# Will this change to a Trainium2 kernel pass its check?

The kernel runs 3 model parts in a row (beit, dsv2, gptneo) on the 8 cores of one Trainium2 chip. It is written with Tile and Bass and kept as a source tree under src/, which a build step joins into one file. The check builds it, runs it in the instruction-level simulator with the race detector on, and compares the outputs with a reference. The source before the change passes.

## The change

~~~diff
--- a/src/beit/loads.py
+++ b/src/beit/loads.py
@@ -15,8 +15,4 @@
     for name, row, key in (("bor", t.bor, "b_o"), ("lsr", t.lsr, "ls_a")):
         out["beit." + name] = (row[:], ins["beit_" + key][:].unsqueeze(0), row)
     return out
-def own_rows(t, ins, pid):
-    x = ins["beit_x"][bass.ds(pid * 64, 64), :]
-    for n in range(2):
-        yield t.xown[64 * n:64 * n + 64, :], x[:, 512 * n:512 * n + 512]
 
--- a/src/beit/out_proj.py
+++ b/src/beit/out_proj.py
@@ -1,15 +1,23 @@
+import concourse.bass as bass
 from concourse import mybir
 from src.beit.config import TILES
 from src.common.consts import first_column
 from src.common.norms import inv_root
 from src.common.order import NUMBER
-from src.common.pe import turn
+from src.common.pe import accumulate, turn
 from src.common.sems import RING
 ALU = mybir.AluOpType
 ACT = mybir.ActivationFunctionType
 def spread(nc, arena, c, bank, row, stop=True):
     for n in range(2):
         mm = nc.tensor.matmul(arena.banks[bank][64 * n:64 * n + 64, :], c.ones[0:1, 0:64], row[:, n * 512:(n + 1) * 512], start=True, stop=stop)
+    return mm
+def choose(nc, c, t, pid):
+    nc.vector.memset(t.sel[:], 0.0)
+    return nc.vector.tensor_copy(t.sel[:, bass.ds(pid // 2, 1), :], c.eye[:, bass.ds(pid % 2 * 64, 64)].unsqueeze(1))
+def own_rows(nc, arena, t):
+    for n in range(2):
+        mm = accumulate(nc, arena.banks[5][64 * n:64 * n + 64, :], ((t.sel[:, i, :], t.x[:, i, n * 512:(n + 1) * 512]) for i in range(4)))
     return mm
 def vectors(nc, arena, c, t, s):
     bd, ls = first_column("beit_b_down"), first_column("beit_ls_m")
@@ -23,18 +31,17 @@
 def project(nc, arena, c, t, s):
     load = NUMBER["beit.wo"]
     nc.tensor.wait_ge(s.ring[load % RING], 16 * (load // RING + 1))
-    spread(nc, arena, c, 5, t.bor, stop=False)
+    spread(nc, arena, c, 4, t.bor, stop=False)
     for k in range(8):
         for n in range(2):
-            mm = nc.tensor.matmul(arena.banks[5][64 * n:64 * n + 64, :], t.mixr[:, k, :], t.wo[:, k, n * 512:(n + 1) * 512],
+            mm = nc.tensor.matmul(arena.banks[4][64 * n:64 * n + 64, :], t.mixr[:, k, :], t.wo[:, k, n * 512:(n + 1) * 512],
                                   start=False, stop=k == 7)
         if k in (0, 7):
             mm.then_inc(s.pe, 1)
-    nc.vector.wait_ge(s.rows, 64)
     nc.vector.wait_ge(s.pe, 2)
-    nc.vector.tensor_tensor(t.x1[:], arena.bank(5), t.lsa[:], ALU.mult).then_inc(s.dve, 1)
+    nc.vector.tensor_tensor(t.x1[:], arena.bank(4), t.lsa[:], ALU.mult).then_inc(s.dve, 1)
     nc.vector.wait_ge(s.dve, 1)
-    nc.vector.tensor_tensor(t.x1[:], t.x1[:], t.xown[:], ALU.add).then_inc(s.dve, 1)
+    nc.vector.tensor_tensor(t.x1[:], t.x1[:], arena.bank(5), ALU.add).then_inc(s.dve, 1)
     nc.vector.wait_ge(s.dve, 2)
     nc.vector.bn_stats(t.stats[:, 0, 0, :], t.x1[:]).then_inc(s.dve, 1)
     nc.vector.wait_ge(s.dve, 3)
--- a/src/beit/plan.py
+++ b/src/beit/plan.py
@@ -18,7 +18,6 @@
     "beit.p": ("act", 2048, [128, 3, 512], BF16),
     "beit.x1": ("down", 16384, [128, 512], F32),
     "beit.hn": ("down", 18432, [128, 512], BF16),
-    "beit.xown": ("up", 0, [128, 512], BF16),
     "beit.lsa": ("up", 1024, [128, 512], BF16),
     "beit.bor": ("up", 2048, [1, 1024], BF16),
     "beit.lsr": ("up", 4096, [1, 1024], BF16),
@@ -47,6 +46,7 @@
     "beit.yrow3": ("const", 7296, [128, 1024], BF16),
     "beit.sq": ("act", 6656, [128, 8, 64], BF16),
     "beit.rinv": ("act", 7680, [128, 64], F32),
+    "beit.sel": ("act", 7168, [128, 4, 64], BF16),
     "beit.stats": ("act", 13312, [128, 4, 2, 6], F32),
     "beit.aggr": ("act", 13504, [128, 4, 2], F32),
     "beit.small": ("act", 13568, [128, 64], F32),
--- a/src/beit/stages.py
+++ b/src/beit/stages.py
@@ -9,26 +9,31 @@
 def flat(x):
     return x[:].rearrange("p r k c -> p r (k c)")
 def start(k):
-    nc, t, d = k.nc, k.b, k.d
+    nc, c, s, t, d = k.nc, k.c, k.s, k.b, k.d
     nc.scalar.preload_act_table_set("natural_log_exp_and_others")
     done = {}
     with k.tc.tile_critical(name="loads_in", done=done):
-        at = k.load(done, "beit.x0", "beit.lsr")
-        pid = nc.sync.partition_id()
-        at = stream.rows(nc, k.s, done, (*loads.own_rows(t, k.ins, pid), *dsv2_loads.own_rows(d, k.ins, pid)), [t.xown, d.kcs], at)
-        at = k.load(done, "dsv2.wqr", "dsv2.wqr", at)
-        at = stream.rows(nc, k.s, done, dsv2_loads.own_tiles(d, k.ins, pid), [d.gown, d.wkvo], at)
-        k.load(done, "beit.wo", "dsv2.lift", at)
-    consts.build(nc, k.c)
-    with k.tc.tile_critical(name="pid", done={(k.s.pool, 1): [], (k.s.dve, 1): []}):
+        k.load(done, "beit.x0", "dsv2.grow")
+    with k.tc.tile_critical(name="pid", done={(s.pool, 1): [], (s.dve, 1): []}):
         k.pid, k.on_dve = nc.gpsimd.partition_id(), nc.vector.partition_id()
-        nc.gpsimd.nop().then_inc(k.s.pool, 1)
-        nc.vector.nop().then_inc(k.s.dve, 1)
+        nc.gpsimd.nop().then_inc(s.pool, 1)
+        nc.vector.nop().then_inc(s.dve, 1)
+    consts.build(nc, c)
+    done = {}
+    with k.tc.tile_critical(name="own", done=done):
+        out_proj.choose(nc, c, t, k.on_dve).then_inc(s.dve, 1)
+        stream.own(nc, s, done, dsv2_loads.own_tiles(d, k.ins, k.pid), d.wkvo, "beit.x3")
+        done[(s.dve, 1)] = [t.sel[:], c.eye[:]]
 def vectors(k):
     arena, c, s, t, done = k.arena, k.c, k.s, k.b, {}
     with k.tc.tile_critical(name="beit_vec", done=done):
         at = out_proj.vectors(k.nc, arena, c, t, s)
         settle(done, s, at, [t.lsa, t.lsr, t.bls, c.cols_a, c.ones, arena.banks[3]])
+def own_rows(k):
+    t, done = k.b, {}
+    with k.tc.tile_critical(name="beit_own", done=done):
+        out_proj.own_rows(k.nc, k.arena, t).then_inc(k.s.pe, 1)
+        done[(k.s.pe, 1)] = [t.sel[:], t.x[:], k.arena.banks[5][:]]
 def attention(k):
     nc, tc, arena, c, s, t = k.nc, k.tc, k.arena, k.c, k.s, k.b
     done = {}
@@ -47,29 +52,30 @@
     land = [t.mixr, t.hall0, t.hall1, t.yall0, t.yall1, t.yall2, t.yall3, k.d.hT, k.d.rall, k.d.wkv]
     with tc.collective(replica_groups=EVERY, shared_outs=[x[:] for x in land], sems=13) as cc:
         scatter(cc, 0, t.mixr[:], t.mixT[:], "R p (S c) -> S p R c")
+        own_rows(k)
         dsv2.fold(k)
         gather(cc, 12, k.d.wkv[:], k.d.wkvs[:])
         vectors(k)
         done = {}
         with tc.tile_critical(name="beit_out", done=done):
             nc.sync.wait_ge(s.pe, 1)
-            k.load(done, "beit.wdn", "dsv2.wg0")
-            warm(nc, arena, c, 4, 8)
+            k.load(done, "beit.wdn", "dsv2.lift")
+            warm(nc, arena, c, 6, 8)
             at = out_proj.project(nc, arena, c, t, s)
-            warm(nc, arena, c, 4, 8)
+            warm(nc, arena, c, 6, 8)
             at = out_proj.norm(nc, arena, c, t, s, at)
             done[(s.act, at[1])] = [t.hs0[:]]
             done[(s.dve, at[2])] = [t.hs1[:]]
             at = out_proj.turn_residual(nc, arena, c, t, s, at)
-            settle(done, s, at, [t.mixr, t.wo, t.lsa, t.xown, t.bor, t.x1, t.stats, t.aggr, t.small, t.hn, t.x1bT, t.bls, c.eye, c.eye32, c.halves, c.ones,
-                                 c.cols_a, c.eps6, *[arena.banks[i] for i in (0, 2, 3, 4, 5, 7)]])
+            settle(done, s, at, [t.mixr, t.wo, t.lsa, t.bor, t.x1, t.stats, t.aggr, t.small, t.hn, t.x1bT, t.bls, c.eye, c.eye32, c.halves, c.ones,
+                                 c.cols_a, c.eps6, *[arena.banks[i] for i in (0, 2, 3, 4, 5, 6, 7)]])
         for p in range(2):
             gather(cc, 1 + p, flat((t.hall0, t.hall1)[p]), (t.hs0, t.hs1)[p][:].rearrange("p k c -> p (k c)"))
         dsv2.tables(k)
         done = {}
         with tc.tile_critical(name="beit_mlp", done=done):
             nc.sync.wait_ge(s.pe, 1)
-            k.load(done, "dsv2.wo", "dsv2.wg2")
+            k.load(done, "dsv2.wo", "dsv2.wg0")
             warm(nc, arena, c, 6, 12)
             at = mlp.up(nc, arena, c, t, s)
             done[(s.pe, at[0])] = [t.wup[:], t.hall0[:], t.hall1[:]]
--- a/src/common/order.py
+++ b/src/common/order.py
@@ -1,11 +1,10 @@
 ORDER = (
-    "beit.x0", "beit.x1", "beit.x2", "beit.x3", "beit.wq", "beit.wk", "beit.wv", "beit.hank0", "beit.hank1", "beit.bor", "beit.lsr",
-    "dsv2.wqr", "beit.wo", "beit.wup",
-    "dsv2.cos", "dsv2.sin", "dsv2.grow", "dsv2.lift",
-    "beit.wdn", "dsv2.wg0",
-    "dsv2.wo", "dsv2.wg2",
-    "gptneo.k0", "gptneo.k1", "dsv2.wu0", "dsv2.wu2",
-    "dsv2.wg1", "dsv2.wu1", "dsv2.sg1", "dsv2.su1", "dsv2.wd0", "dsv2.wd1", "dsv2.wd2", "dsv2.wd3",
+    "beit.x0", "beit.x1", "beit.x2", "beit.x3", "beit.wq", "beit.wk", "beit.wv", "beit.hank0", "beit.hank1", "dsv2.wqr", "beit.wo", "beit.wup",
+    "beit.bor", "beit.lsr", "dsv2.cos", "dsv2.sin", "dsv2.grow",
+    "beit.wdn", "dsv2.lift",
+    "dsv2.wo", "dsv2.wg0",
+    "gptneo.k0", "gptneo.k1", "dsv2.wu0",
+    "dsv2.wg2", "dsv2.wu2", "dsv2.wg1", "dsv2.wu1", "dsv2.sg1", "dsv2.su1", "dsv2.wd0", "dsv2.wd1", "dsv2.wd2", "dsv2.wd3",
     "gptneo.wq", "gptneo.wk", "gptneo.wv", "gptneo.v0", "gptneo.v1", "gptneo.wo",
 )
 NUMBER = {name: n for n, name in enumerate(ORDER)}
--- a/src/common/sems.py
+++ b/src/common/sems.py
@@ -2,7 +2,7 @@
 class Sems:
     def __init__(self, tc):
         self.pe, self.act, self.dve, self.pool, self.sp = (tc.alloc_semaphore(n) for n in ("pe", "act", "dve", "pool", "sp"))
-        self.rows = tc.alloc_semaphore("rows")
+        self.own = tc.alloc_semaphore("own")
         self.first = tc.alloc_semaphore("first")
         self.cols_a, self.cols_b = tc.alloc_semaphore("cols_a"), tc.alloc_semaphore("cols_b")
         self.ring = [tc.alloc_semaphore(f"ring{i}") for i in range(RING)]
--- a/src/common/stream.py
+++ b/src/common/stream.py
@@ -10,10 +10,10 @@
         nc.sync.nop().then_inc(s.sp, 1)
         done[(s.sp, at + i + 1)] = [tensor[:]]
     return at + len(numbers)
-def rows(nc, s, done, pairs, tensors, at):
+def own(nc, s, done, pairs, tensor, behind):
+    nc.gpsimd.wait_ge(s.ring[NUMBER[behind] % RING], 16 * (NUMBER[behind] // RING + 1))
     for dst, src in pairs:
-        nc.sync.dma_start(dst, src).then_inc(s.rows, 16)
-    nc.sync.nop().then_inc(s.sp, 1)
-    done[(s.sp, at + 1)] = [x[:] for x in tensors]
-    return at + 1
+        nc.gpsimd.dma_start(dst, src).then_inc(s.own, 16)
+    nc.gpsimd.nop().then_inc(s.pool, 1)
+    done[(s.pool, 1)] = [tensor[:]]
 
--- a/src/dsv2/loads.py
+++ b/src/dsv2/loads.py
@@ -20,13 +20,7 @@
         out["dsv2." + name] = (t.cst[:, n, :], ins["dsv2_" + name][:, :].rearrange("(p i) c -> p (i c)", i=3), t.cst)
     out["dsv2.grow"] = (t.grow[:], ins["dsv2_gates"][:, 0].unsqueeze(0), t.grow)
     return out
-def own_rows(t, ins, pid):
-    own = bass.ds((pid * 64 + 256) % 384, 64)
-    for q, name in ((0, "cos"), (3, "sin")):
-        yield t.kcs[:, q * 32:(q + 1) * 32], ins["dsv2_" + name][own, :]
 def own_tiles(t, ins, pid):
     for n in range(2):
-        rows = bass.ds(pid * 128 + 1024 * n, 128)
-        yield t.gown[:, n:n + 1], ins["dsv2_g_a"][rows].unsqueeze(1)
-        yield t.wkvo[:, n, :], ins["dsv2_w_kv"][rows, :]
+        yield t.wkvo[:, n, :], ins["dsv2_w_kv"][bass.ds(pid * 128 + 1024 * n, 128), :]
 
--- a/src/dsv2/plan.py
+++ b/src/dsv2/plan.py
@@ -12,12 +12,13 @@
     "dsv2.wd": ("down", 0, [128, 7, 2048], BF16),
     "dsv2.diag": ("act", 2048, [128, 16, 128], BF16),
     "dsv2.down": ("act", 6144, [128, 2, 128], BF16),
-    "dsv2.gown": ("const", 9984, [128, 2], BF16),
-    "dsv2.gownf": ("const", 10016, [128, 2], F32),
+    "dsv2.gown": ("const", 9984, [128, 2], F32),
     "dsv2.qtab": ("const", 3200, [128, 384], F32),
     "dsv2.cs": ("const", 4736, [128, 3, 128], BF16),
     "dsv2.kcs": ("const", 5504, [64, 128], BF16),
-    "dsv2.cst": ("const", 7936, [128, 2, 96], BF16),
+    "dsv2.cst": ("const", 7296, [128, 2, 96], BF16),
+    "dsv2.tab": ("const", 7680, [128, 384], BF16),
+    "dsv2.town": ("const", 8448, [128, 64], BF16),
     "dsv2.grow": ("const", 8960, [1, 384], BF16),
     "dsv2.gates": ("const", 5760, [128, 2, 384], BF16),
     "dsv2.lsrc": ("const", 7296, [128, 5, 64], BF16),
--- a/src/dsv2/stages.py
+++ b/src/dsv2/stages.py
@@ -15,7 +15,7 @@
         done = {}
         with tc.tile_critical(name="dsv2_entry", done=done):
             nc.sync.wait_ge(s.pe, 3)
-            k.load(done, "gptneo.k0", "dsv2.wu2")
+            k.load(done, "gptneo.k0", "dsv2.wu0")
             at = latents.norm(nc, arena, c, t, s)
             query.piece(nc, arena, t, 0)
             query.piece(nc, arena, t, 1)
@@ -61,7 +61,7 @@
     done = {}
     with tc.tile_critical(name="dsv2_up", done=done):
         nc.sync.wait_ge(s.pe, 1)
-        k.load(done, "dsv2.wg1", "gptneo.wo")
+        k.load(done, "dsv2.wg2", "gptneo.wo")
         warm(nc, arena, c, 7, 8)
         at = hidden.up(nc, arena, c, t, s)
         settle(done, s, at, [t.xg0, t.xg1, t.wg, t.wu, t.ssall, t.rst, t.rstg, t.gates, t.t1, t.t2, t.sil, t.hid, c.ones, c.eye, c.ones32,
--- a/src/dsv2/start.py
+++ b/src/dsv2/start.py
@@ -3,8 +3,8 @@
 def fold(k):
     s, t, done = k.s, k.d, {}
     with k.tc.tile_critical(name="dsv2_fold", done=done):
-        at = weights.fold_own(k.nc, k.arena, k.c, t, s, (0, 0, 0, 0))
-        settle(done, s, at, [t.gown, t.gownf, t.down, t.wkvo, t.wkvs, k.c.eye, k.arena.banks[3], k.arena.banks[7]])
+        at = weights.fold_own(k.nc, k.arena, k.c, t, s, k.on_dve, (0, 0, 0, 0))
+        settle(done, s, at, [t.gown, t.down, t.wkvo, t.wkvs, k.c.eye, k.c.cols_b, k.arena.banks[3], k.arena.banks[7]])
     done = {}
     with k.tc.tile_critical(name="dsv2_fold_q", done=done):
         at = weights.fold_query(k.nc, k.arena, k.c, t, s)
@@ -12,8 +12,8 @@
 def tables(k):
     s, t, done = k.s, k.d, {}
     with k.tc.tile_critical(name="dsv2_tables", done=done):
-        at = weights.tables(k.nc, k.arena, k.c, t, s, config.SCALE)
-        settle(done, s, at, [t.cs, t.cst, t.kcs, t.grow, t.gates, t.qtab, k.c.eye, k.c.ones, k.arena.banks[1], k.arena.banks[7]])
+        at = weights.tables(k.nc, k.arena, k.c, t, s, config.SCALE, k.on_dve)
+        settle(done, s, at, [t.cs, t.cst, t.kcs, t.tab, t.town, t.grow, t.gates, t.qtab, k.c.eye, k.c.ones, k.arena.banks[1], k.arena.banks[7]])
 def landing(k):
     return [k.d.hT[:, p, :, :, :] for p in range(4)]
 
--- a/src/dsv2/weights.py
+++ b/src/dsv2/weights.py
@@ -1,3 +1,4 @@
+import concourse.bass as bass
 from concourse import mybir
 from src.common.consts import first_column
 from src.common.order import NUMBER
@@ -30,15 +31,16 @@
     nc.vector.tensor_copy(w[:, :, :, 192:224], w[:, :, :, 160:192])
     nc.vector.tensor_copy(w[:, :, :, 224:256], w[:, :, :, 128:160]).then_inc(s.dve, 1)
     return 8, 4, 13, 0
-def fold_own(nc, arena, c, t, s, at):
+def fold_own(nc, arena, c, t, s, pid, at):
     pe, act, dve, pool = at
-    nc.vector.wait_ge(s.rows, 128)
-    nc.vector.tensor_copy(t.gownf[:], t.gown[:]).then_inc(s.dve, 1)
+    g = first_column("dsv2_g_a")
+    gains = c.cols_b[:, g:g + 16].rearrange("p (n k) -> p n k", n=2)
+    nc.vector.tensor_copy(t.gown[:].unsqueeze(2), gains[:, :, bass.ds(pid, 1)]).then_inc(s.dve, 1)
     nc.vector.wait_ge(s.dve, dve + 1)
     for n in range(2):
-        last = nc.vector.tensor_scalar(t.down[:, n, :], c.eye[:], t.gownf[:, n:n + 1], None, ALU.mult)
+        last = nc.vector.tensor_scalar(t.down[:, n, :], c.eye[:], t.gown[:, n:n + 1], None, ALU.mult)
     last.then_inc(s.dve, 1)
-    nc.tensor.wait_ge(s.rows, 128)
+    nc.tensor.wait_ge(s.own, 32)
     nc.tensor.wait_ge(s.dve, dve + 2)
     for bank, cols in ((7, slice(0, 512)), (3, slice(512, 576))):
         out = arena.bank(bank, cols.stop - cols.start)
@@ -48,7 +50,7 @@
     nc.vector.wait_ge(s.pe, pe + 2)
     empty(nc, s, False, t.wkvs[:, 512:576], arena.bank(3, 64))
     return pe + 2, act + 1, dve + 3, pool
-def tables(nc, arena, c, t, s, scale):
+def tables(nc, arena, c, t, s, scale, pid):
     for name, engine in (("grow", nc.tensor), ("cos", nc.vector), ("sin", nc.vector)):
         load = NUMBER["dsv2." + name]
         engine.wait_ge(s.ring[load % RING], 16 * (load // RING + 1))
@@ -58,9 +60,6 @@
     nc.vector.tensor_copy(t.cs[:, :, 0:64].rearrange("p i (d c) -> p i d c", d=2), cos.unsqueeze(2).broadcast_to([128, 3, 2, 32]))
     nc.vector.tensor_copy(t.cs[:, :, 96:128], sin)
     nc.vector.tensor_scalar(t.cs[:, :, 64:96], sin, -1.0, None, ALU.mult).then_inc(s.dve, 1)
-    nc.vector.wait_ge(s.rows, 64)
-    nc.vector.tensor_copy(t.kcs[:, 32:64], t.kcs[:, 0:32])
-    nc.vector.tensor_scalar(t.kcs[:, 64:96], t.kcs[:, 96:128], -1.0, None, ALU.mult)
     nc.vector.memset(t.gates[64:128, 1, :], 1.0)
     out = arena.bank16(7)
     nc.tensor.wait_ge(s.dve, 1)
@@ -69,7 +68,14 @@
     nc.vector.tensor_copy(t.gates[:, 0, :], gates)
     nc.vector.tensor_copy(t.gates[0:64, 1, :], gates[0:64, :])
     nc.vector.wait_ge(s.pe, 2)
-    nc.vector.tensor_scalar(t.qtab[:].rearrange("c (p i) -> c i p", i=3), out[:, 0:384].rearrange("c (i p) -> c i p", i=3),
-                            scale, None, ALU.mult).then_inc(s.dve, 1)
-    return 2, 0, 2, 0
+    nc.vector.tensor_copy(t.tab[:].rearrange("c (p i) -> c i p", i=3), out[:, 0:384].rearrange("c (i p) -> c i p", i=3)).then_inc(s.dve, 1)
+    nc.vector.wait_ge(s.dve, 2)
+    nc.vector.tensor_copy(t.town[:], t.tab[:, bass.ds((pid * 64 + 256) % 384, 64)]).then_inc(s.dve, 1)
+    nc.tensor.wait_ge(s.dve, 3)
+    own = arena.bank16(7)[0:64, 384:512]
+    nc.tensor.transpose(own, t.town[:], c.eye[:]).then_inc(s.pe, 1)
+    nc.vector.tensor_scalar(t.qtab[:], t.tab[:], scale, None, ALU.mult)
+    nc.vector.wait_ge(s.pe, 3)
+    nc.vector.tensor_copy(t.kcs[:], own).then_inc(s.dve, 1)
+    return 3, 0, 4, 0
 
~~~

## Review

The first question is how src/beit/plan.py places the tiles: who lies at the bytes of beit.sel (act 7168, 512 bytes a partition if counted in bytes) and next to beit.rinv?

~~~text
$ cat -n src/beit/plan.py | sed -n '1,70p'
1	from src.common.arena import BF16, F32
2	TABLE = {
3	    "beit.wq": ("early", 0, [128, 8, 128], BF16),
4	    "beit.wk": ("early", 2048, [128, 8, 128], BF16),
5	    "beit.wv": ("early", 4096, [128, 8, 128], BF16),
6	    "beit.wo": ("early", 6144, [128, 8, 1024], BF16),
7	    "beit.wup": ("early", 22528, [128, 8, 512], BF16),
8	    "beit.wdn": ("early", 30720, [128, 4, 1024], BF16),
9	    "beit.hank": ("early", 38912, [128, 2, 896], BF16),
10	    "beit.x": ("down", 0, [128, 4, 1024], BF16),
11	    "beit.h": ("down", 8192, [128, 4, 1024], BF16),
12	    "beit.hT": ("down", 16384, [128, 8, 512], BF16),
13	    "beit.qT": ("down", 24576, [128, 512], BF16),
14	    "beit.kT": ("down", 25600, [128, 512], BF16),
15	    "beit.v": ("down", 26624, [128, 4, 128], BF16),
16	    "beit.mixT": ("down", 27648, [128, 512], BF16),
17	    "beit.pt": ("down", 8192, [128, 2, 4, 512], BF16),
18	    "beit.p": ("act", 2048, [128, 3, 512], BF16),
19	    "beit.x1": ("down", 16384, [128, 512], F32),
20	    "beit.hn": ("down", 18432, [128, 512], BF16),
21	    "beit.xown": ("up", 0, [128, 512], BF16),
22	    "beit.lsa": ("up", 1024, [128, 512], BF16),
23	    "beit.bor": ("up", 2048, [1, 1024], BF16),
24	    "beit.lsr": ("up", 4096, [1, 1024], BF16),
25	    "beit.hs0": ("act", 8192, [128, 4, 64], BF16),
26	    "beit.hs1": ("act", 8704, [128, 4, 64], BF16),
27	    "beit.x1bT": ("act", 9216, [128, 8, 64], F32),
28	    "beit.hall0": ("up", 10240, [128, 8, 4, 64], BF16),
29	    "beit.hall1": ("up", 14336, [128, 8, 4, 64], BF16),
30	    "beit.yall0": ("up", 18432, [128, 8, 2, 64], BF16),
31	    "beit.yall1": ("up", 20480, [128, 8, 2, 64], BF16),
32	    "beit.yall2": ("up", 22528, [128, 8, 2, 64], BF16),
33	    "beit.yall3": ("up", 24576, [128, 8, 2, 64], BF16),
34	    "beit.mixr": ("up", 26624, [128, 8, 64], BF16),
35	    "beit.ysrc0": ("down", 8192, [128, 8, 2, 64], BF16),
36	    "beit.ysrc1": ("down", 10240, [128, 8, 2, 64], BF16),
37	    "beit.ysrc2": ("down", 12288, [128, 8, 2, 64], BF16),
38	    "beit.ysrc3": ("down", 14336, [128, 8, 2, 64], BF16),
39	    "beit.hid": ("down", 24576, [128, 4, 512], BF16),
40	    "beit.y0p0": ("act", 8192, [128, 2, 64], BF16),
41	    "beit.y0p1": ("act", 8448, [128, 2, 64], BF16),
42	    "beit.y0p2": ("act", 8704, [128, 2, 64], BF16),
43	    "beit.y0p3": ("act", 8960, [128, 2, 64], BF16),
44	    "beit.yrow0": ("act", 8448, [128, 1024], BF16),
45	    "beit.yrow1": ("act", 10496, [128, 1024], BF16),
46	    "beit.yrow2": ("raw", 27648, [128, 1024], BF16),
47	    "beit.yrow3": ("const", 7296, [128, 1024], BF16),
48	    "beit.sq": ("act", 6656, [128, 8, 64], BF16),
49	    "beit.rinv": ("act", 7680, [128, 64], F32),
50	    "beit.stats": ("act", 13312, [128, 4, 2, 6], F32),
51	    "beit.aggr": ("act", 13504, [128, 4, 2], F32),
52	    "beit.small": ("act", 13568, [128, 64], F32),
53	    "beit.gb": ("act", 13856, [128, 2, 8], F32),
54	    "beit.bls": ("act", 13824, [128, 8], F32),
55	}
~~~

beit.sel takes act bytes 7168 to 7680 (4 x 64 x 2), beit.sq takes 6656 to 7680 (8 x 64 x 2), so they overlap; beit.rinv starts at 7680. Which steps does src/beit/stages.py run between choose and own_rows?

~~~text
$ cat -n src/beit/stages.py | sed -n '1,80p'
1	from src.beit import attention as mix
2	from src.beit import finish, loads, mlp, norm_in, out_proj, qkv
3	from src.common import consts, stream
4	from src.common.exchange import EVERY, gather, scatter
5	from src.common.sems import settle
6	from src.common.warm import warm
7	from src.dsv2 import loads as dsv2_loads
8	from src.dsv2 import start as dsv2
9	def flat(x):
10	    return x[:].rearrange("p r k c -> p r (k c)")
11	def start(k):
12	    nc, t, d = k.nc, k.b, k.d
13	    nc.scalar.preload_act_table_set("natural_log_exp_and_others")
14	    done = {}
15	    with k.tc.tile_critical(name="loads_in", done=done):
16	        at = k.load(done, "beit.x0", "beit.lsr")
17	        pid = nc.sync.partition_id()
18	        at = stream.rows(nc, k.s, done, (*loads.own_rows(t, k.ins, pid), *dsv2_loads.own_rows(d, k.ins, pid)), [t.xown, d.kcs], at)
19	        at = k.load(done, "dsv2.wqr", "dsv2.wqr", at)
20	        at = stream.rows(nc, k.s, done, dsv2_loads.own_tiles(d, k.ins, pid), [d.gown, d.wkvo], at)
21	        k.load(done, "beit.wo", "dsv2.lift", at)
22	    consts.build(nc, k.c)
23	    with k.tc.tile_critical(name="pid", done={(k.s.pool, 1): [], (k.s.dve, 1): []}):
24	        k.pid, k.on_dve = nc.gpsimd.partition_id(), nc.vector.partition_id()
25	        nc.gpsimd.nop().then_inc(k.s.pool, 1)
26	        nc.vector.nop().then_inc(k.s.dve, 1)
27	def vectors(k):
28	    arena, c, s, t, done = k.arena, k.c, k.s, k.b, {}
29	    with k.tc.tile_critical(name="beit_vec", done=done):
30	        at = out_proj.vectors(k.nc, arena, c, t, s)
31	        settle(done, s, at, [t.lsa, t.lsr, t.bls, c.cols_a, c.ones, arena.banks[3]])
32	def attention(k):
33	    nc, tc, arena, c, s, t = k.nc, k.tc, k.arena, k.c, k.s, k.b
34	    done = {}
35	    with tc.tile_critical(name="beit_in", done=done):
36	        warm(nc, arena, c, 5, 12)
37	        consts.load_first(nc, c, s, k.ins)
38	        consts.load_columns(nc, c, s, k.ins)
39	        at = norm_in.run(nc, arena, c, t, s)
40	        done.update({(s.dve, at[2] + 1): [c.cols_a[:]], (s.dve, at[2] + 3): [c.cols_b[:]]})
41	        at = qkv.run(nc, arena, c, t, s, at)
42	        at = mix.run(nc, arena, c, t, s, at)
43	        settle(done, s, at, [t.x, t.h, t.hT, t.stats, t.aggr, t.small, t.wq, t.wk, t.wv, t.qT, t.kT, t.v, t.p, t.pt, t.mixT, t.hank,
44	                             t.gb, c.eye, c.flip, c.ones, c.first, c.rows_a, c.rows_b, c.eps6, *arena.banks])
45	def feed_forward(k):
46	    nc, tc, arena, c, s, t = k.nc, k.tc, k.arena, k.c, k.s, k.b
47	    land = [t.mixr, t.hall0, t.hall1, t.yall0, t.yall1, t.yall2, t.yall3, k.d.hT, k.d.rall, k.d.wkv]
48	    with tc.collective(replica_groups=EVERY, shared_outs=[x[:] for x in land], sems=13) as cc:
49	        scatter(cc, 0, t.mixr[:], t.mixT[:], "R p (S c) -> S p R c")
50	        dsv2.fold(k)
51	        gather(cc, 12, k.d.wkv[:], k.d.wkvs[:])
52	        vectors(k)
53	        done = {}
54	        with tc.tile_critical(name="beit_out", done=done):
55	            nc.sync.wait_ge(s.pe, 1)
56	            k.load(done, "beit.wdn", "dsv2.wg0")
57	            warm(nc, arena, c, 4, 8)
58	            at = out_proj.project(nc, arena, c, t, s)
59	            warm(nc, arena, c, 4, 8)
60	            at = out_proj.norm(nc, arena, c, t, s, at)
61	            done[(s.act, at[1])] = [t.hs0[:]]
62	            done[(s.dve, at[2])] = [t.hs1[:]]
63	            at = out_proj.turn_residual(nc, arena, c, t, s, at)
64	            settle(done, s, at, [t.mixr, t.wo, t.lsa, t.xown, t.bor, t.x1, t.stats, t.aggr, t.small, t.hn, t.x1bT, t.bls, c.eye, c.eye32, c.halves, c.ones,
65	                                 c.cols_a, c.eps6, *[arena.banks[i] for i in (0, 2, 3, 4, 5, 7)]])
66	        for p in range(2):
67	            gather(cc, 1 + p, flat((t.hall0, t.hall1)[p]), (t.hs0, t.hs1)[p][:].rearrange("p k c -> p (k c)"))
68	        dsv2.tables(k)
69	        done = {}
70	        with tc.tile_critical(name="beit_mlp", done=done):
71	            nc.sync.wait_ge(s.pe, 1)
72	            k.load(done, "dsv2.wo", "dsv2.wg2")
73	            warm(nc, arena, c, 6, 12)
74	            at = mlp.up(nc, arena, c, t, s)
75	            done[(s.pe, at[0])] = [t.wup[:], t.hall0[:], t.hall1[:]]
76	            at = mlp.down(nc, arena, t, s, at)
77	            for p, y in enumerate((t.ysrc0, t.ysrc1, t.ysrc2, t.ysrc3)):
78	                done.setdefault((s.act, at[1] - 6 + 2 * p), []).append(y[:])
79	            settle(done, s, at, [t.wdn, t.hid, c.cols_a, c.ones, c.eye, *arena.banks])
80	        for p in range(4):
~~~

Where does src/ name the tiles sq, rinv and xown, places in const and act, the semaphores rows and own, cols_b, and partition ids?

~~~text
$ grep -rnE '\.sq\b|\.rinv\b|"const", |"act", |s\.rows|s\.own|\.rows\(|xown|partition_id|cols_b\b' src
src/gptneo/stages.py:27:        var = norm.over_features(nc, arena, c, h, 6, t.sq, of_sq)
src/gptneo/stages.py:48:        settle(done, s, h.last(), [d.y16all, d.hid, d.wd, t.xT, t.cen, t.hg, t.sq, t.wq, t.wk, t.wv,
src/gptneo/stages.py:49:                                   c.eye, c.ones, c.cols_a, c.cols_b, c.eps5])
src/gptneo/norm.py:11:    return h.mark("dve", nc.vector.tensor_copy(t.hg[:, :, 16], c.cols_b[:, at:at + 16]))
src/gptneo/norm.py:23:    of_hg = h.mark("dve", nc.vector.tensor_tensor(t.hg[:, :, 0:16], t.cen[:], over_tokens(c.cols_b, "gptneo_g_a"), ALU.mult))
src/gptneo/norm.py:24:    return of_hg, h.mark("dve", nc.vector.tensor_tensor(t.sq[:], t.cen[:], t.cen[:], ALU.mult))
src/gptneo/norm.py:27:    nc.scalar.wait_ge(*h.mark("act", nc.scalar.activation(t.rst[:], arena.bank(6, 16), ACT.Ln, bias=c.eps5[:], scale=1.0 / 2048)))
src/gptneo/norm.py:28:    return h.mark("act", nc.scalar.activation(t.rst[:], t.rst[:], ACT.Exp, scale=-0.5))
src/gptneo/plan.py:12:    "gptneo.sq": ("up", 22016, [128, 16, 16], BF16),
src/gptneo/attention.py:22:    nc.vector.wait_ge(*h.mark("act", nc.scalar.activation(t.pe[:], sc, ACT.Exp, bias=m[:, 0:1], accum_out=m[:, 1:2])))
src/schedule.py:36:        dsv2.rows(k, 0)
src/schedule.py:39:        dsv2.rows(k, 1)
src/common/stream.py:15:        nc.sync.dma_start(dst, src).then_inc(s.rows, 16)
src/common/counts.py:2:    ENGINES = ("pe", "act", "dve", "pool")
src/common/consts.py:6:    "const.eye": ("const", 0, [P, P], BF16),
src/common/consts.py:7:    "const.flip": ("const", 256, [P, P], BF16),
src/common/consts.py:8:    "const.ones": ("const", 512, [P, P], BF16),
src/common/consts.py:9:    "const.mask": ("const", 768, [P, P], BF16),
src/common/consts.py:10:    "const.eye32": ("const", 1024, [P, P], F32),
src/common/consts.py:11:    "const.ones32": ("const", 1536, [P, P], F32),
src/common/consts.py:12:    "const.halves": ("const", 10240, [P, P], F32),
src/common/consts.py:13:    "const.rows_a": ("const", 2048, [P, P], BF16),
src/common/consts.py:14:    "const.rows_b": ("const", 2304, [P, P], BF16),
src/common/consts.py:15:    "const.cols_a": ("const", 2560, [P, 64], F32),
src/common/consts.py:16:    "const.cols_b": ("const", 2816, [P, 64], F32),
src/common/consts.py:17:    "const.first": ("const", 3136, [P, 2, 8], BF16),
src/common/consts.py:18:    "const.eps6": ("const", 3072, [P, 1], F32),
src/common/consts.py:19:    "const.eps5": ("const", 3104, [P, 1], F32),
src/common/consts.py:49:    for group, rows, sem in (("a", c.rows_a, s.cols_a), ("b", c.rows_b, s.cols_b)):
src/common/consts.py:59:    rows, sem = (c.rows_a, s.cols_a) if group == "a" else (c.rows_b, s.cols_b)
src/common/consts.py:64:    cols = c.cols_a if group == "a" else c.cols_b
src/common/sems.py:4:        self.pe, self.act, self.dve, self.pool, self.sp = (tc.alloc_semaphore(n) for n in ("pe", "act", "dve", "pool", "sp"))
src/common/sems.py:7:        self.cols_a, self.cols_b = tc.alloc_semaphore("cols_a"), tc.alloc_semaphore("cols_b")
src/beit/stages.py:17:        pid = nc.sync.partition_id()
src/beit/stages.py:18:        at = stream.rows(nc, k.s, done, (*loads.own_rows(t, k.ins, pid), *dsv2_loads.own_rows(d, k.ins, pid)), [t.xown, d.kcs], at)
src/beit/stages.py:20:        at = stream.rows(nc, k.s, done, dsv2_loads.own_tiles(d, k.ins, pid), [d.gown, d.wkvo], at)
src/beit/stages.py:24:        k.pid, k.on_dve = nc.gpsimd.partition_id(), nc.vector.partition_id()
src/beit/stages.py:40:        done.update({(s.dve, at[2] + 1): [c.cols_a[:]], (s.dve, at[2] + 3): [c.cols_b[:]]})
src/beit/stages.py:64:            settle(done, s, at, [t.mixr, t.wo, t.lsa, t.xown, t.bor, t.x1, t.stats, t.aggr, t.small, t.hn, t.x1bT, t.bls, c.eye, c.eye32, c.halves, c.ones,
src/beit/stages.py:85:        gather(cc, 11, k.d.rall[:], t.rinv[0:1, :])
(108 lines in all)
~~~

src/beit/stages.py defines attention at lines 32 to 44, and the scatter stands inside feed_forward at line 49; rinv was shown at line 85, the use of beit.sq was not shown, and 108 lines matched with 40 shown. What places lie around dsv2.tab, dsv2.town, dsv2.cst, dsv2.gown and dsv2.wkvo?

~~~text
$ cat -n src/dsv2/plan.py | sed -n '1,75p'
1	from src.common.arena import BF16, F32
2	TABLE = {
3	    "dsv2.wqr": ("raw", 0, [128, 16, 384], BF16),
4	    "dsv2.wkv": ("raw", 12288, [128, 8, 576], BF16),
5	    "dsv2.wkvo": ("raw", 21504, [128, 2, 576], BF16),
6	    "dsv2.wkvs": ("raw", 23808, [128, 576], BF16),
7	    "dsv2.wqc": ("attn", 0, [128, 8, 512], BF16),
8	    "dsv2.lift": ("attn", 17408, [128, 4, 512], BF16),
9	    "dsv2.wo": ("attn", 21504, [128, 16, 256], BF16),
10	    "dsv2.wg": ("gate", 0, [128, 16, 880], BF16),
11	    "dsv2.wu": ("up", 0, [128, 16, 880], BF16),
12	    "dsv2.wd": ("down", 0, [128, 7, 2048], BF16),
13	    "dsv2.diag": ("act", 2048, [128, 16, 128], BF16),
14	    "dsv2.down": ("act", 6144, [128, 2, 128], BF16),
15	    "dsv2.gown": ("const", 9984, [128, 2], BF16),
16	    "dsv2.gownf": ("const", 10016, [128, 2], F32),
17	    "dsv2.qtab": ("const", 3200, [128, 384], F32),
18	    "dsv2.cs": ("const", 4736, [128, 3, 128], BF16),
19	    "dsv2.kcs": ("const", 5504, [64, 128], BF16),
20	    "dsv2.cst": ("const", 7936, [128, 2, 96], BF16),
21	    "dsv2.grow": ("const", 8960, [1, 384], BF16),
22	    "dsv2.gates": ("const", 5760, [128, 2, 384], BF16),
23	    "dsv2.lsrc": ("const", 7296, [128, 5, 64], BF16),
24	    "dsv2.latn": ("const", 7936, [64, 512], BF16),
25	    "dsv2.krot": ("const", 8960, [64, 2, 64], BF16),
26	    "dsv2.ktmp": ("const", 9216, [64, 2, 64], F32),
27	    "dsv2.small": ("const", 9728, [128, 64], F32),
28	    "dsv2.hT": ("attn", 8192, [128, 4, 8, 2, 64], BF16),
29	    "dsv2.rall": ("act", 0, [1, 8, 64], F32),
30	    "dsv2.rq": ("act", 2048, [128, 384], F32),
31	    "dsv2.lat": ("early", 8192, [128, 8, 5, 64], BF16),
32	    "dsv2.mix0": ("early", 13312, [128, 8, 384], BF16),
33	    "dsv2.mix1": ("early", 19456, [128, 8, 384], BF16),
34	    "dsv2.resid": ("early", 25600, [128, 6, 2, 64], BF16),
35	    "dsv2.qn": ("early", 27648, [128, 2, 384], BF16),
36	    "dsv2.qr": ("early", 29184, [128, 2, 384], BF16),
37	    "dsv2.kn": ("early", 30720, [128, 2, 384], BF16),
38	    "dsv2.v": ("early", 32256, [128, 3, 256], BF16),
39	    "dsv2.pt": ("early", 33792, [128, 2, 3, 384], BF16),
40	    "dsv2.p": ("early", 38400, [128, 3, 384], BF16),
41	    "dsv2.latv": ("act", 2048, [128, 4, 384], BF16),
42	    "dsv2.mixs0": ("act", 5120, [128, 384], BF16),
43	    "dsv2.mixs1": ("act", 5888, [128, 384], BF16),
44	    "dsv2.x2T": ("raw", 24576, [128, 2, 384], F32),
45	    "dsv2.residg": ("act", 6656, [128, 2, 384], BF16),
46	    "dsv2.xgs0": ("early", 35328, [128, 192], BF16),
47	    "dsv2.xgs1": ("early", 35712, [128, 192], BF16),
48	    "dsv2.xgs2": ("early", 36096, [128, 384], BF16),
49	    "dsv2.sq": ("early", 36864, [128, 2, 384], BF16),
50	    "dsv2.ssrow": ("early", 38400, [1, 384], F32),
51	    "dsv2.x2n": ("act", 5376, [128, 3, 256], F32),
52	    "dsv2.xg0": ("early", 0, [128, 8, 384], BF16),
53	    "dsv2.xg1": ("early", 6144, [128, 8, 384], BF16),
54	    "dsv2.ssall": ("early", 40960, [8, 384], F32),
55	    "dsv2.rst": ("early", 27648, [128, 384], F32),
56	    "dsv2.rstg": ("early", 29184, [128, 2, 384], F32),
57	    "dsv2.t1": ("early", 32256, [128, 2, 384], F32),
58	    "dsv2.t2": ("early", 35328, [128, 2, 384], F32),
59	    "dsv2.sil": ("early", 38400, [128, 2, 384], BF16),
60	    "dsv2.hid": ("act", 0, [128, 7, 384], BF16),
61	    "dsv2.ysrc0": ("early", 13312, [128, 2048], BF16),
62	    "dsv2.ysrc1": ("early", 17408, [128, 2048], BF16),
63	    "dsv2.ysrc2": ("early", 21504, [128, 2048], BF16),
64	    "dsv2.yall0": ("gate", 0, [128, 8, 256], BF16),
65	    "dsv2.yall1": ("gate", 4096, [128, 8, 256], BF16),
66	    "dsv2.y16all": ("gate", 12288, [128, 8, 256], BF16),
67	    "dsv2.y1all0": ("up", 0, [128, 8, 256], BF16),
68	    "dsv2.y1all1": ("up", 4096, [128, 8, 256], BF16),
69	    "dsv2.y1all2": ("up", 8192, [128, 8, 256], BF16),
70	    "dsv2.four": ("up", 12288, [128, 4, 256], F32),
71	    "dsv2.y16s": ("gate", 22016, [128, 16, 16], BF16),
72	    "dsv2.y1n0": ("gate", 25088, [128, 256], BF16),
73	    "dsv2.y1n1": ("gate", 25600, [128, 256], BF16),
74	    "dsv2.y1n2": ("gate", 26112, [128, 256], BF16),
75	}
~~~

stages.py defines start, attention and feed_forward but does not show the calls to them. How do loads wait on a ring in the stream helpers?

~~~text
$ grep -rnE '^' src/common/stream.py
1:from src.common.order import NUMBER, ORDER
2:from src.common.sems import RING
3:def issue(nc, s, loads, done, first, last, at=0):
4:    numbers = range(NUMBER[first], NUMBER[last] + 1)
5:    for i, n in enumerate(numbers):
6:        dst, src, tensor = loads[ORDER[n]]
7:        if n >= RING:
8:            nc.sync.wait_ge(s.ring[n % RING], 16 * (n // RING))
9:        nc.sync.dma_start(dst, src).then_inc(s.ring[n % RING], 16)
10:        nc.sync.nop().then_inc(s.sp, 1)
11:        done[(s.sp, at + i + 1)] = [tensor[:]]
12:    return at + len(numbers)
13:def rows(nc, s, done, pairs, tensors, at):
14:    for dst, src in pairs:
15:        nc.sync.dma_start(dst, src).then_inc(s.rows, 16)
16:    nc.sync.nop().then_inc(s.sp, 1)
17:    done[(s.sp, at + 1)] = [x[:] for x in tensors]
18:    return at + 1
~~~

How does src/common/consts.py build c.eye, and how is cols_b filled?

~~~text
$ cat -n src/common/consts.py | sed -n '1,75p'
1	from concourse import mybir
2	from src.common.arena import BF16, F32, P
3	ALU = mybir.AluOpType
4	MASKED = -(2.0 ** 100)
5	TABLE = {
6	    "const.eye": ("const", 0, [P, P], BF16),
7	    "const.flip": ("const", 256, [P, P], BF16),
8	    "const.ones": ("const", 512, [P, P], BF16),
9	    "const.mask": ("const", 768, [P, P], BF16),
10	    "const.eye32": ("const", 1024, [P, P], F32),
11	    "const.ones32": ("const", 1536, [P, P], F32),
12	    "const.halves": ("const", 10240, [P, P], F32),
13	    "const.rows_a": ("const", 2048, [P, P], BF16),
14	    "const.rows_b": ("const", 2304, [P, P], BF16),
15	    "const.cols_a": ("const", 2560, [P, 64], F32),
16	    "const.cols_b": ("const", 2816, [P, 64], F32),
17	    "const.first": ("const", 3136, [P, 2, 8], BF16),
18	    "const.eps6": ("const", 3072, [P, 1], F32),
19	    "const.eps5": ("const", 3104, [P, 1], F32),
20	}
21	COLUMNS = {
22	    "a": [("beit_b_q", 1), ("beit_b_k", 1), ("beit_b_v", 1), ("beit_g_m", 8),
23	          ("beit_b_m", 8), ("beit_b_up", 4), ("beit_b_down", 8), ("beit_ls_m", 8), ("gptneo_b_o", 16)],
24	    "b": [("dsv2_g_a", 16), ("dsv2_g_c", 4), ("dsv2_g_m", 2), ("gptneo_g_a", 16), ("gptneo_b_a", 16)],
25	}
26	def first_column(name):
27	    for group in COLUMNS.values():
28	        at = 0
29	        for key, n in group:
30	            if key == name:
31	                return at
32	            at += n
33	    raise KeyError(name)
34	def build(nc, c):
35	    g = nc.gpsimd
36	    g.memset(c.ones[:], 1.0)
37	    g.memset(c.ones32[:], 1.0)
38	    g.affine_select(c.eye[:], c.ones[:], [[-1, P]], ALU.is_equal, 0.0, base=0, channel_multiplier=1)
39	    g.affine_select(c.flip[:], c.ones[:], [[1, P]], ALU.is_equal, 0.0, base=1 - P, channel_multiplier=1)
40	    g.affine_select(c.eye32[:], c.ones32[:], [[-1, P]], ALU.is_equal, 0.0, base=0, channel_multiplier=1)
41	    g.memset(c.halves[:], 0.0)
42	    for at in (-64, 0, 64):
43	        g.affine_select(c.halves[:], c.halves[:], [[-1, P]], ALU.not_equal, 0.5, base=at, channel_multiplier=1)
44	    g.memset(c.eps6[:], 1e-6)
45	    g.memset(c.eps5[:], 1e-5)
46	    g.memset(c.mask[:], 0.0)
47	    g.affine_select(c.mask[:], c.mask[:], [[-1, P]], ALU.is_ge, MASKED, base=0, channel_multiplier=1)
48	def load_columns(nc, c, s, ins):
49	    for group, rows, sem in (("a", c.rows_a, s.cols_a), ("b", c.rows_b, s.cols_b)):
50	        at = 0
51	        for key, n in COLUMNS[group]:
52	            nc.scalar.dma_start(rows[at:at + n, :], ins[key][:].rearrange("(k p) -> k p", p=P)).then_inc(sem, 16)
53	            at += n
54	def load_first(nc, c, s, ins):
55	    for n, key in enumerate(("beit_g_a", "beit_b_a")):
56	        nc.scalar.dma_start(c.first[:, n, :], ins[key][:].rearrange("(p k) -> p k", k=8)).then_inc(s.first, 16)
57	def turn_columns(nc, arena, c, s, group, bank):
58	    n = sum(n for _, n in COLUMNS[group])
59	    rows, sem = (c.rows_a, s.cols_a) if group == "a" else (c.rows_b, s.cols_b)
60	    nc.tensor.wait_ge(sem, 16 * len(COLUMNS[group]))
61	    nc.tensor.transpose(arena.bank16(bank)[:, 0:n], rows[0:n, :], c.eye[0:n, 0:n]).then_inc(s.pe, 1)
62	def keep_columns(nc, arena, c, s, group, bank):
63	    n = sum(n for _, n in COLUMNS[group])
64	    cols = c.cols_a if group == "a" else c.cols_b
65	    nc.vector.tensor_copy(cols[:, 0:n], arena.bank16(bank)[:, 0:n]).then_inc(s.dve, 1)
~~~

In stream.issue, a load n from RING on waits on the ring semaphore for load n-RING (stream.py lines 7 and 8), and beit.bor moves from number 9, ahead of beit.wo (12), to number 12, behind beit.wo (10). The hazards are beit.bor read unwaited, beit.sel over beit.sq, the holders of bank 5 and bank 6, the const tiles and the wkvo wait. What do vectors and project wait for before t.bor?

~~~text
$ cat -n src/beit/out_proj.py | sed -n '1,80p'
1	from concourse import mybir
2	from src.beit.config import TILES
3	from src.common.consts import first_column
4	from src.common.norms import inv_root
5	from src.common.order import NUMBER
6	from src.common.pe import turn
7	from src.common.sems import RING
8	ALU = mybir.AluOpType
9	ACT = mybir.ActivationFunctionType
10	def spread(nc, arena, c, bank, row, stop=True):
11	    for n in range(2):
12	        mm = nc.tensor.matmul(arena.banks[bank][64 * n:64 * n + 64, :], c.ones[0:1, 0:64], row[:, n * 512:(n + 1) * 512], start=True, stop=stop)
13	    return mm
14	def vectors(nc, arena, c, t, s):
15	    bd, ls = first_column("beit_b_down"), first_column("beit_ls_m")
16	    for load in (NUMBER["beit.bor"], NUMBER["beit.lsr"]):
17	        nc.tensor.wait_ge(s.ring[load % RING], 16 * (load // RING + 1))
18	    spread(nc, arena, c, 3, t.lsr).then_inc(s.pe, 1)
19	    nc.vector.tensor_tensor(t.bls[:], c.cols_a[:, bd:bd + 8], c.cols_a[:, ls:ls + 8], ALU.mult).then_inc(s.dve, 1)
20	    nc.scalar.wait_ge(s.pe, 1)
21	    nc.scalar.copy(t.lsa[:], arena.bank(3)).then_inc(s.act, 1)
22	    return 1, 1, 1, 0
23	def project(nc, arena, c, t, s):
24	    load = NUMBER["beit.wo"]
25	    nc.tensor.wait_ge(s.ring[load % RING], 16 * (load // RING + 1))
26	    spread(nc, arena, c, 5, t.bor, stop=False)
27	    for k in range(8):
28	        for n in range(2):
29	            mm = nc.tensor.matmul(arena.banks[5][64 * n:64 * n + 64, :], t.mixr[:, k, :], t.wo[:, k, n * 512:(n + 1) * 512],
30	                                  start=False, stop=k == 7)
31	        if k in (0, 7):
32	            mm.then_inc(s.pe, 1)
33	    nc.vector.wait_ge(s.rows, 64)
34	    nc.vector.wait_ge(s.pe, 2)
35	    nc.vector.tensor_tensor(t.x1[:], arena.bank(5), t.lsa[:], ALU.mult).then_inc(s.dve, 1)
36	    nc.vector.wait_ge(s.dve, 1)
37	    nc.vector.tensor_tensor(t.x1[:], t.x1[:], t.xown[:], ALU.add).then_inc(s.dve, 1)
38	    nc.vector.wait_ge(s.dve, 2)
39	    nc.vector.bn_stats(t.stats[:, 0, 0, :], t.x1[:]).then_inc(s.dve, 1)
40	    nc.vector.wait_ge(s.dve, 3)
41	    nc.vector.bn_aggr(t.aggr[:, 0, :], t.stats[:, 0, 0, :]).then_inc(s.dve, 1)
42	    return 2, 0, 4, 0
43	def norm(nc, arena, c, t, s, at):
44	    pe, act, dve, pool = at
45	    g, b = first_column("beit_g_m"), first_column("beit_b_m")
46	    both, gap, var = arena.bank(2, 2), t.small[:, 0:1], t.small[:, 1:2]
47	    nc.tensor.wait_ge(s.dve, dve)
48	    nc.tensor.matmul(both, c.halves[:], t.aggr[:, 0, :], start=True, stop=True).then_inc(s.pe, 1)
49	    nc.vector.wait_ge(s.pe, pe + 1)
50	    nc.vector.tensor_tensor(gap, t.aggr[:, 0, 0:1], both[:, 0:1], ALU.subtract).then_inc(s.dve, 1)
51	    nc.vector.wait_ge(s.dve, dve + 1)
52	    nc.vector.scalar_tensor_tensor(var, gap, gap, both[:, 1:2], ALU.mult, ALU.add).then_inc(s.dve, 1)
53	    nc.scalar.wait_ge(s.dve, dve + 2)
54	    inv_root(nc, s, act, var, var, c.eps6[:])
55	    nc.vector.wait_ge(s.act, act + 2)
56	    nc.vector.tensor_scalar(t.hn[:], t.x1[:], both[:, 0:1], var, ALU.subtract, ALU.mult).then_inc(s.dve, 1)
57	    nc.tensor.wait_ge(s.dve, dve + 3)
58	    for p in range(2):
59	        turn(nc, arena.bank16((7, 3)[p]), (t.hn[:, k * 128:(k + 1) * 128] for k in (2 * p, 2 * p + 1)), c.eye).then_inc(s.pe, 1)
60	    for p, hs in enumerate((t.hs0, t.hs1)):
61	        tp = arena.bank16((7, 3)[p])
62	        (nc.scalar, nc.vector)[p].wait_ge(s.pe, pe + 2 + p)
63	        for i, j in enumerate(TILES[p]):
64	            n, k = j // 4, j % 4
65	            src = tp[:, k % 2 * 128 + n * 64:k % 2 * 128 + n * 64 + 64]
66	            gain, bias = c.cols_a[:, g + j:g + j + 1], c.cols_a[:, b + j:b + j + 1]
67	            if p:
68	                last = nc.vector.tensor_scalar(hs[:, i, :], src, gain, bias, ALU.mult, ALU.add)
69	            else:
70	                last = nc.scalar.activation(hs[:, i, :], src, ACT.Identity, bias=bias, scale=gain)
71	        last.then_inc((s.act, s.dve)[p], 1)
72	    return pe + 3, act + 3, dve + 4, pool
73	def turn_residual(nc, arena, c, t, s, at):
74	    pe, act, dve, pool = at
75	    xt = arena.bank(0)
76	    turn(nc, xt, (t.x1[:, k * 128:(k + 1) * 128] for k in range(4)), c.eye32).then_inc(s.pe, 1)
77	    nc.vector.wait_ge(s.pe, pe + 1)
78	    nc.vector.tensor_tensor(t.x1bT[:].rearrange("p (n k) t -> p k n t", n=2), xt.rearrange("p (k n t) -> p k n t", k=4, n=2),
79	                            t.bls[:].rearrange("p (n k) -> p k n", n=2).unsqueeze(3).broadcast_to([128, 4, 2, 64]), ALU.add).then_inc(s.dve, 1)
80	    return pe + 1, act, dve + 1, pool
~~~

In out_proj.py, vectors waits for beit.bor by name (lines 16 and 17). Which lines of src/ hold RING or NUMBER?

~~~text
$ grep -rnE 'RING|NUMBER|def bank|alloc|beit\.sq|t\.sq\b.*b|"(early|gate|attn|raw|act|down|up|const)":|\bsq\[|\.sq\[' src
src/gptneo/norm.py:24:    return of_hg, h.mark("dve", nc.vector.tensor_tensor(t.sq[:], t.cen[:], t.cen[:], ALU.mult))
src/gptneo/attention.py:2:from src.common.order import NUMBER
src/gptneo/attention.py:3:from src.common.sems import RING
src/gptneo/attention.py:28:    for load in (NUMBER["gptneo.v0"], NUMBER["gptneo.v1"]):
src/gptneo/attention.py:29:        nc.tensor.wait_ge(s.ring[load % RING], 16 * (load // RING + 1))
src/gptneo/weights.py:1:from src.common.order import NUMBER
src/gptneo/weights.py:3:from src.common.sems import RING
src/gptneo/weights.py:6:    load = NUMBER[f"gptneo.k{h}"]
src/gptneo/weights.py:7:    nc.tensor.wait_ge(s.ring[load % RING], 16 * (load // RING + 1))
src/gptneo/out_proj.py:3:from src.common.order import NUMBER
src/gptneo/out_proj.py:5:from src.common.sems import RING
src/gptneo/out_proj.py:11:    load = NUMBER["gptneo.wo"]
src/gptneo/out_proj.py:12:    nc.tensor.wait_ge(s.ring[load % RING], 16 * (load // RING + 1))
src/gptneo/qkv.py:2:from src.common.order import NUMBER
src/gptneo/qkv.py:4:from src.common.sems import RING
src/gptneo/qkv.py:9:    w, load = getattr(t, name), NUMBER["gptneo." + name]
src/gptneo/qkv.py:10:    nc.tensor.wait_ge(s.ring[load % RING], 16 * (load // RING + 1))
src/common/arena.py:6:    "const": (0, 10752),
src/common/arena.py:7:    "gate": (10752, 28160),
src/common/arena.py:8:    "up": (38912, 28160),
src/common/arena.py:9:    "down": (67072, 28672),
src/common/arena.py:10:    "attn": (95744, 29696),
src/common/arena.py:11:    "raw": (125440, 30720),
src/common/arena.py:12:    "early": (156160, 42496),
src/common/arena.py:13:    "act": (198656, 13984),
src/common/arena.py:19:        slab = nc.alloc_sbuf_tensor("arena", [P, END - BASE - 64], mybir.dt.uint8)
src/common/arena.py:21:        self.banks = [nc.alloc_psum_tensor(f"bank{i}", [P, 512], F32) for i in range(8)]
src/common/arena.py:28:        return self.nc.alloc_sbuf_tensor_at(name, list(shape), dtype, offset=BASE + first + at)
src/common/arena.py:29:    def bank(self, i, cols=512, rows=P):
src/common/arena.py:31:    def bank16(self, i):
src/common/stream.py:1:from src.common.order import NUMBER, ORDER
src/common/stream.py:2:from src.common.sems import RING
src/common/stream.py:4:    numbers = range(NUMBER[first], NUMBER[last] + 1)
src/common/stream.py:7:        if n >= RING:
src/common/stream.py:8:            nc.sync.wait_ge(s.ring[n % RING], 16 * (n // RING))
src/common/stream.py:9:        nc.sync.dma_start(dst, src).then_inc(s.ring[n % RING], 16)
src/common/order.py:11:NUMBER = {name: n for n, name in enumerate(ORDER)}
src/common/sems.py:1:RING = 24
src/common/sems.py:4:        self.pe, self.act, self.dve, self.pool, self.sp = (tc.alloc_semaphore(n) for n in ("pe", "act", "dve", "pool", "sp"))
src/common/sems.py:5:        self.rows = tc.alloc_semaphore("rows")
(98 lines in all)
~~~

RING is 24 (sems.py line 1), and vectors waits for beit.bor and beit.lsr by number (lines 16 and 17), so a late beit.bor is covered there. The late loads remain: does fold_query, fold_own or tables wait for dsv2.lift, and which banks and counts do they use?

~~~text
$ cat -n src/dsv2/weights.py | sed -n '1,80p'
1	from concourse import mybir
2	from src.common.consts import first_column
3	from src.common.order import NUMBER
4	from src.common.pe import accumulate, empty, turn
5	from src.common.sems import RING
6	ALU = mybir.AluOpType
7	def diagonals(nc, c, t, s):
8	    g = first_column("dsv2_g_a")
9	    for k in range(8):
10	        for j in (k, 8 + k):
11	            d = nc.vector.tensor_scalar(t.diag[:, j, :], c.eye[:], c.cols_b[:, g + j:g + j + 1], None, ALU.mult)
12	        d.then_inc(s.dve, 1)
13	    return 0, 0, 8, 0
14	def fold_query(nc, arena, c, t, s):
15	    load = NUMBER["dsv2.wqr"]
16	    nc.tensor.wait_ge(s.ring[load % RING], 16 * (load // RING + 1))
17	    diagonals(nc, c, t, s)
18	    for k in range(8):
19	        out = arena.bank((0, 2, 1, 6)[k % 4], 384)
20	        if k >= 4:
21	            nc.tensor.wait_ge((s.act, s.dve)[k % 2], k // 2 - 1 + 8 * (k % 2))
22	        nc.tensor.wait_ge(s.dve, k + 1)
23	        nc.tensor.matmul(out, t.diag[:, k, :], t.wqr[:, k, :], start=True, stop=False)
24	        nc.tensor.matmul(out, t.diag[:, 8 + k, :], t.wqr[:, 8 + k, :], start=False, stop=True).then_inc(s.pe, 1)
25	        (nc.scalar, nc.vector)[k % 2].wait_ge(s.pe, k + 1)
26	        empty(nc, s, k % 2 == 0, t.wqc[:, k, :].rearrange("p (h c) -> p h c", h=2)[:, :, 0:192], out.rearrange("p (h c) -> p h c", h=2))
27	    w = t.wqc[:, :, :].rearrange("p k (h c) -> p k h c", h=2)
28	    nc.vector.wait_ge(s.act, 4)
29	    nc.vector.wait_ge(s.dve, 12)
30	    nc.vector.tensor_copy(w[:, :, :, 192:224], w[:, :, :, 160:192])
31	    nc.vector.tensor_copy(w[:, :, :, 224:256], w[:, :, :, 128:160]).then_inc(s.dve, 1)
32	    return 8, 4, 13, 0
33	def fold_own(nc, arena, c, t, s, at):
34	    pe, act, dve, pool = at
35	    nc.vector.wait_ge(s.rows, 128)
36	    nc.vector.tensor_copy(t.gownf[:], t.gown[:]).then_inc(s.dve, 1)
37	    nc.vector.wait_ge(s.dve, dve + 1)
38	    for n in range(2):
39	        last = nc.vector.tensor_scalar(t.down[:, n, :], c.eye[:], t.gownf[:, n:n + 1], None, ALU.mult)
40	    last.then_inc(s.dve, 1)
41	    nc.tensor.wait_ge(s.rows, 128)
42	    nc.tensor.wait_ge(s.dve, dve + 2)
43	    for bank, cols in ((7, slice(0, 512)), (3, slice(512, 576))):
44	        out = arena.bank(bank, cols.stop - cols.start)
45	        accumulate(nc, out, ((t.down[:, n, :], t.wkvo[:, n, cols]) for n in range(2))).then_inc(s.pe, 1)
46	    nc.scalar.wait_ge(s.pe, pe + 1)
47	    empty(nc, s, True, t.wkvs[:, 0:512], arena.bank(7))
48	    nc.vector.wait_ge(s.pe, pe + 2)
49	    empty(nc, s, False, t.wkvs[:, 512:576], arena.bank(3, 64))
50	    return pe + 2, act + 1, dve + 3, pool
51	def tables(nc, arena, c, t, s, scale):
52	    for name, engine in (("grow", nc.tensor), ("cos", nc.vector), ("sin", nc.vector)):
53	        load = NUMBER["dsv2." + name]
54	        engine.wait_ge(s.ring[load % RING], 16 * (load // RING + 1))
55	    gates = arena.bank(1, 384)
56	    nc.tensor.matmul(gates, c.ones[0:1, :], t.grow[:], start=True, stop=True).then_inc(s.pe, 1)
57	    cos, sin = (t.cst[:, n, :].rearrange("p (i c) -> p i c", i=3) for n in range(2))
58	    nc.vector.tensor_copy(t.cs[:, :, 0:64].rearrange("p i (d c) -> p i d c", d=2), cos.unsqueeze(2).broadcast_to([128, 3, 2, 32]))
59	    nc.vector.tensor_copy(t.cs[:, :, 96:128], sin)
60	    nc.vector.tensor_scalar(t.cs[:, :, 64:96], sin, -1.0, None, ALU.mult).then_inc(s.dve, 1)
61	    nc.vector.wait_ge(s.rows, 64)
62	    nc.vector.tensor_copy(t.kcs[:, 32:64], t.kcs[:, 0:32])
63	    nc.vector.tensor_scalar(t.kcs[:, 64:96], t.kcs[:, 96:128], -1.0, None, ALU.mult)
64	    nc.vector.memset(t.gates[64:128, 1, :], 1.0)
65	    out = arena.bank16(7)
66	    nc.tensor.wait_ge(s.dve, 1)
67	    turn(nc, out, (t.cs[:, i, :] for i in range(3)), c.eye).then_inc(s.pe, 1)
68	    nc.vector.wait_ge(s.pe, 1)
69	    nc.vector.tensor_copy(t.gates[:, 0, :], gates)
70	    nc.vector.tensor_copy(t.gates[0:64, 1, :], gates[0:64, :])
71	    nc.vector.wait_ge(s.pe, 2)
72	    nc.vector.tensor_scalar(t.qtab[:].rearrange("c (p i) -> c i p", i=3), out[:, 0:384].rearrange("c (i p) -> c i p", i=3),
73	                            scale, None, ALU.mult).then_inc(s.dve, 1)
74	    return 2, 0, 2, 0
~~~

The load order hazard has another side: sync in dsv2_up issues dsv2.wg2 only after s.pe reaches 1. What waits stand in src/dsv2/hidden.py for parts of wg and wu ahead of the first increment of s.pe?

~~~text
$ grep -rnE 'NUMBER\[|ring\[|"(wg|wu|sg|su|lift)|wg[0-9]|wu[0-9]|\.lift|then_inc\(s\.pe|PIECES|PARTS|CHUNKS|name="dsv2_|def ' src/dsv2/hidden.py
grep: src/dsv2/hidden.py: No such file or directory
~~~

tables and fold_query do not wait for dsv2.lift; src/dsv2/hidden.py does not exist. The new choose writes t.sel twice on nc.vector, memset then tensor_copy, with no wait on s.dve between them, while project waits on s.dve between its dependent vector steps. Does the race detector order two writes of the same engine?

~~~text
$ grep -rnE '[Ss]ame.engine|in.order|program order|write.after.write|WAW|race detect' docs
(library or docs, not printed)
~~~

The grep did not settle it but pointed to docs/trainium-docs/engines/02-vector-engine.md, lines 325 to 354, on unwaited pairs of vector instructions. Does a later tensor_copy with dynamic addresses count as held behind the memset of t.sel, or does the detector report the two writes?

~~~text
$ cat -n docs/trainium-docs/engines/02-vector-engine.md | sed -n '318,362p'
(library or docs, not printed)
~~~

Both writes of t.sel start at partition 0. Lines 333 to 346 of 02-vector-engine.md do not say outright that the detector reports a double write. With no wait on s.dve between the two writes, a report of the double write stays likely. Does the changed kernel pass?

## Verdict

1. The change drops beit.xown and picks the own rows from t.x with t.sel on the tensor engine; gains and the own table slice come from SBUF, wkvo moves to the gpsimd queue, and loads are renumbered.
2. beit.bor (now 12, behind beit.wo at 10) is closed: vectors, out_proj.py lines 16 and 17, waits for it by number, and stages.py runs vectors before project.
3. dsv2.lift loads later; fold_query, fold_own and tables in weights.py do not read it. Its reader was not opened: open.
4. dsv2.wg2 is issued after sync waits for s.pe 1 in dsv2_up. Whether the first increment needs it was not read: open.
5. Memory: dsv2.cst 7296 to 7680, dsv2.tab to 8448 and dsv2.town to 8576 are disjoint and end before dsv2.grow at 8960. beit.sel shares act bytes 7168 to 7680 with beit.sq, whose use was not read; likely harmless.
6. Bank 5 stays free of fold (7, 3, 0, 2, 1, 6), vectors (3) and norm (2, 7, 3); the warm-up moves to 6. The row layout of beit_x in t.x was not read: open.
7. The heaviest risk: choose, inside tile_critical, writes all of t.sel by memset, then part of it by tensor_copy on nc.vector, with no wait on s.dve between them. Elsewhere project waits on s.dve between dependent vector steps. Both writes start in one quadrant. The detector likely reports two unordered writes.

Forecast: data race.

## The check

~~~text
tile_stack_beit_dsv2_gptneo.py: 47 modules, 1748 lines
E   concourse.bass_interp.WorkerRaceCondition: Worker process crashed during simulation: 1 (exit code 1), 2 (exit code 1), 3 (exit code 1), 4 (exit code 1), 5 (exit code 1), 6 (exit code 1), 7 (exit code 1), 8 (exit code 1)
E   Worker 1 raised bass_rust.RaceCondition: Single-core race (core 0)
E   WRITE(timed_kernel/beit.sel_154) without proper synchronization with prior op WRITE(timed_kernel/beit.sel_154) which is DVE instruction #1, but this WRITE is only synchronized with DVE instructions through #0.
E   Prior Instruction I-347 : DVE Memset out=[dt.uint32@timed_kernel/beit.sel_154_set:[[128, 128], [1, 128]]] mode=Const constant=0  layer=timed_kernel
E   Current Instruction I-348 : DVE TensorCopy wait:S[Pool_88]>=3 out=[dt.bfloat16@timed_kernel/beit.sel_154_set:R[DVE_tmp_3688][[256, 128], [1, 64]]] in=[dt.bfloat16@timed_kernel/const.eye_94_set:R[DVE_tmp_3696][[128, 128], [1, 64]]]  update:S[dve]++1 layer=timed_kernel
E   Prior WRITE AP: PhysicalAccessPattern(ap=[[128, 128], [1, 128]], offset=0, dtype=dt.uint32, dynamic_ap_info=None, memref='timed_kernel/beit.sel_154', memsetref='timed_kernel/beit.sel_154_set', shape_register=None, bass_ap=None)
E   Current WRITE AP: PhysicalAccessPattern(ap=[[256, 128], [1, 64]], offset=0, dtype=dt.bfloat16, dynamic_ap_info=None, memref='timed_kernel/beit.sel_154', memsetref='timed_kernel/beit.sel_154_set', shape_register=None, bass_ap=None)
E   Shadow view of prior WRITE:8
E   Shadow view of current WRITE:34
E   Prior Instruction Traceback:
E     File "test_sim_stack_beit_dsv2_gptneo.py", line 1161, in test_tile_stack_beit_dsv2_gptneo
E       _rtest()
E     File "test_sim_stack_beit_dsv2_gptneo.py", line 867, in test_tile_stack_beit_dsv2_gptneo
E       _ret = tile_stack_beit_dsv2_gptneo_kernel(tc, ins, outs)
E     File "src/main.py:6, in tile_stack_beit_dsv2_gptneo_kernel
E       schedule__run(tc, ins, outs)
E     File "src/schedule.py:29, in schedule__run
E       beit_stages__start(k)
E     File "src/beit/stages.py:24, in beit_stages__start
E       beit_out_proj__choose(nc, c, t, k.on_dve).then_inc(s.dve, 1)
E     File "src/beit/out_proj.py:16, in beit_out_proj__choose
E       nc.vector.memset(t.sel[:], 0.0)
E   Current Instruction Traceback:
E     File "test_sim_stack_beit_dsv2_gptneo.py", line 1161, in test_tile_stack_beit_dsv2_gptneo
E       _rtest()
E     File "test_sim_stack_beit_dsv2_gptneo.py", line 867, in test_tile_stack_beit_dsv2_gptneo
E       _ret = tile_stack_beit_dsv2_gptneo_kernel(tc, ins, outs)
E     File "src/main.py:6, in tile_stack_beit_dsv2_gptneo_kernel
E       schedule__run(tc, ins, outs)
E     File "src/schedule.py:29, in schedule__run
E       beit_stages__start(k)
E     File "src/beit/stages.py:24, in beit_stages__start
E       beit_out_proj__choose(nc, c, t, k.on_dve).then_inc(s.dve, 1)
E     File "src/beit/out_proj.py:17, in beit_out_proj__choose
E       return nc.vector.tensor_copy(t.sel[:, beit_out_proj__bass.ds(pid // 2, 1), :], c.eye[:, beit_out_proj__bass.ds(pid % 2 * 64, 64)].unsqueeze(1))
E   caused by RuntimeError: in instruction I-348: OpDebugInfo(OpDebugInfoData { op_name: None, tensorizer_id: None, filename: Some("tile_stack_beit_dsv2_gptneo.py"), lineno: Some(564), bass_funcname: Some("beit_out_proj__choose"), kernel_name: Some("test_tile_stack_beit_dsv2_gptneo:timed_kernel"), 
E   (The other workers' errors are in this exception's `raised`, and on stderr.)
1 failed
~~~

## Finding the cause

The answer to the question is no: the detector names DVE I-347 Memset and I-348 TensorCopy, both writing beit.sel, the second synchronized with DVE only through #0. This patch asks whether an increment on the memset and a wait before the copy let the kernel pass.

The RaceCondition names WRITE beit.sel by DVE Memset I-347 (src/beit/out_proj.py line 16) and WRITE beit.sel by DVE TensorCopy I-348 (line 17). The memset clears all 4 x 64 columns of t.sel and the tensor_copy then overwrites one block of 64. The TensorCopy waits only for Pool_88 to reach 3; the memset carries no increment, and the vector engine has no wait on it. The detector counts the copy as synchronized with DVE instructions through #0, while the memset is #1. Both stand in the tile_critical named own, where the kernel itself has to order its instructions. The added function choose, called from start in src/beit/stages.py, set it off. The only increment of s.dve in that block comes from the copy, so one more moves its final count from 1 to 2.

~~~diff
--- a/src/beit/out_proj.py
+++ b/src/beit/out_proj.py
@@ -12,8 +12,9 @@
     for n in range(2):
         mm = nc.tensor.matmul(arena.banks[bank][64 * n:64 * n + 64, :], c.ones[0:1, 0:64], row[:, n * 512:(n + 1) * 512], start=True, stop=stop)
     return mm
-def choose(nc, c, t, pid):
-    nc.vector.memset(t.sel[:], 0.0)
+def choose(nc, c, t, s, pid):
+    nc.vector.memset(t.sel[:], 0.0).then_inc(s.dve, 1)
+    nc.vector.wait_ge(s.dve, 1)
     return nc.vector.tensor_copy(t.sel[:, bass.ds(pid // 2, 1), :], c.eye[:, bass.ds(pid % 2 * 64, 64)].unsqueeze(1))
 def own_rows(nc, arena, t):
     for n in range(2):
--- a/src/beit/stages.py
+++ b/src/beit/stages.py
@@ -21,9 +21,9 @@
     consts.build(nc, c)
     done = {}
     with k.tc.tile_critical(name="own", done=done):
-        out_proj.choose(nc, c, t, k.on_dve).then_inc(s.dve, 1)
+        out_proj.choose(nc, c, t, s, k.on_dve).then_inc(s.dve, 1)
         stream.own(nc, s, done, dsv2_loads.own_tiles(d, k.ins, k.pid), d.wkvo, "beit.x3")
-        done[(s.dve, 1)] = [t.sel[:], c.eye[:]]
+        done[(s.dve, 2)] = [t.sel[:], c.eye[:]]
 def vectors(k):
     arena, c, s, t, done = k.arena, k.c, k.s, k.b, {}
     with k.tc.tile_critical(name="beit_vec", done=done):
~~~

The race on beit.sel likely goes away, since the copy starts after the memset has raised s.dve to 1, and later users wait for 2. The kernel likely passes; the readers of dsv2.wg2 and dsv2.lift and the row layout of beit.x were not read and remain the doubt.

~~~text
tile_stack_beit_dsv2_gptneo.py: 47 modules, 1749 lines
Relative error of output 0 in the simulator: 3.510e-03
Relative error of output 1 in the simulator: 5.940e-03
Relative error of output 2 in the simulator: 6.601e-03
1 passed
~~~

The fix was run again with one part left out at a time (lines of the changed kernel):
- src/beit/out_proj.py:15: needed; without it: E   TypeError: beit_out_proj__choose() takes 4 positional arguments but 5 were given
- src/beit/stages.py:24: needed; without it: E   TypeError: beit_out_proj__choose() missing 1 required positional argument: 'pid'
- src/beit/stages.py:26: needed; without it: E   AssertionError: tile_critical(done=...) (traced at src/beit/stages.py:23): the body adds 2 to Sem103 (dve), but done= lists 1

## Why

In src/beit/out_proj.py, choose clears t.sel with a memset on nc.vector and then overwrites one block with tensor_copy on the same engine. In the failing version, the memset had no increment and no wait on s.dve stood between the two, inside the tile_critical named own. The check raised RaceCondition on these two DVE writes to beit.sel. With an increment on the memset, a wait for 1 before the copy and the done count raised to 2, the kernel passed. No run left out the wait or the increment alone.

Inside this tile_critical, two vector writes to the same bytes of t.sel failed with no wait on s.dve between them and passed with a wait on s.dve, the pattern project already used between its two writes of t.x1 before the change.

Read before the verdict: src/beit/plan.py:1-70, src/beit/stages.py:1-80, src/dsv2/plan.py:1-75, src/common/consts.py:1-75, src/beit/out_proj.py:1-80, src/dsv2/weights.py:1-80, docs/trainium-docs/engines/02-vector-engine.md:318-362.
